# Will this change to a Trainium2 kernel pass its check?

The kernel runs 3 model parts in a row (tinystar, lstm, stablelm) on the 8 cores of one Trainium2 chip. It is written with Tile and Bass and kept as a source tree under src/, which a build step joins into one file. The check builds it, runs it in the instruction-level simulator with the race detector on, and compares the outputs with a reference. The source before the change passes.

## The change

~~~diff
--- a/src/common/norm.py
+++ b/src/common/norm.py
@@ -1,18 +1,17 @@
 from src.common.types import P, Act, Alu
-def stats(s, c, chunks, p, eps):
-    nc = s.lanes.nc
+def stats(s, chunks, p, eps):
     for i, x in enumerate(chunks):
-        s.dve.mark(nc.vector.bn_stats(p.st[:, i, :], x))
-    finish_stats(s, c, p, eps)
-def finish_stats(s, c, p, eps):
+        s.dve.mark(s.lanes.nc.vector.bn_stats(p.st[:, i, :], x))
+    finish_stats(s, p, eps)
+def finish_stats(s, p, eps):
     nc = s.lanes.nc
     s.dve.wait_self()
     s.dve.mark(nc.vector.bn_aggr(p.mv[:], p.st[:]))
     s.dve.wait_self()
-    n = s.dve.mark(nc.vector.tensor_scalar(p.rstd[:], p.mv[:, 1:2], eps, None, Alu.add))
-    s.pool.wait(s.dve, n)
-    n = s.pool.mark(nc.gpsimd.tensor_tensor(p.rstd[:], p.rstd[:], c.minus_half[:], Alu.pow))
-    s.dve.wait(s.pool, n)
+    s.dve.mark(nc.vector.tensor_scalar(p.rstd[:], p.mv[:, 1:2], eps, None, Alu.add))
+    s.done(s.dve, p.st, p.mv, p.rstd)
+def power(lanes, c, p):
+    lanes.nc.gpsimd.tensor_tensor(p.rstd[:], p.rstd[:], c.minus_half[:], Alu.pow)
 def centre(s, out, x, p):
     return s.dve.mark(s.lanes.nc.vector.tensor_scalar(out, x, p.mv[:, 0:1], p.rstd[:, 0:1], Alu.subtract, Alu.mult))
 def turn(s, c, bank, ps, tiles, ready):
--- a/src/duet.py
+++ b/src/duet.py
@@ -1,3 +1,4 @@
+from src.common import norm
 from src.common.order import Section
 from src.lstm import cell, project, start, steps
 from src.stablelm import attend, heads, load, output
@@ -26,10 +27,11 @@
         return lambda s: project.pair(s, self.arena, self.c, self.ls, i, 7)
     def first_rows(self, s):
         project.first_rows(s, self.arena, self.c, self.ls, 6)
-    def normed(self, s):
-        ready = heads.statistics(s, self.c, self.sl)
-        heads.turned(s, self.arena, self.c, self.sl, ready)
+    def statistics(self, s):
+        heads.statistics(s, self.sl)
         load.own_input(s, self.c, self.sl, self.own[4])
+    def turned(self, s):
+        heads.turned(s, self.arena, self.c, self.sl)
     def qkv(self, part):
         return lambda s: heads.project(s, self.arena, self.c, self.sl, part)
     def spread(self, s):
@@ -40,8 +42,8 @@
             (self.second_drive, self.own_inputs(0), self.turn(2), self.by_step(2), self.by_step(3), self.pump(1)),
             (self.own_inputs(1), self.drive(1, range(4)), self.turn(2), self.pump(1)),
             (self.project(0), self.first_rows, self.turn(2), self.by_step(4), self.pump(1)),
-            (self.by_step(5), self.own_inputs(2), self.drive(2, range(4)), self.turn(2), self.pump(1)),
-            (self.normed, self.by_step(6), self.turn(2), self.pump(1)),
+            (self.by_step(5), self.own_inputs(2), self.drive(2, range(4)), self.statistics, self.turn(2), self.pump(1)),
+            (self.turned, self.by_step(6), self.turn(2), self.pump(1)),
             (self.by_step(7), self.own_inputs(3), self.drive(3, range(4)), self.qkv(0), self.pump(1)),
             (self.qkv(1), self.project(1), self.turn(1), self.pump(1)),
             (self.spread, self.project(2), self.turn(2), self.pump(1)),
@@ -56,14 +58,19 @@
             steps.run(lanes, arena, c, ls, n, self.exchange, pieces)
             if n == 2:
                 self.exchange.gather(sl.x[:], ls.first[:])
+            if n == 3:
+                norm.power(lanes, c, sl)
+            if n == 5:
+                lanes.nc.gpsimd.memset(sl.qx[:], 0.0)
         with Section(lanes, "last_rows") as s:
             self.keys.turn(s, 32 - self.keys.next)
             self.stream.pump(s, len(self.stream.loads) - self.stream.sent)
             self.project(3)(s)
+        for px in sl.px:
+            lanes.nc.gpsimd.memset(px[:], 0.0)
         send_outputs()
         with Section(lanes, "decode") as s:
             d = attend.Decode(s, arena, c, sl)
-            d.prepare()
             for g in range(4):
                 d.scores(g)
             for g in range(4):
--- a/src/schedule.py
+++ b/src/schedule.py
@@ -21,7 +21,7 @@
     keys = stablelm_load.cache(sl.keys, ins["stablelm_k_past"])
     values = stablelm_load.cache(sl.values, ins["stablelm_v_past"])
     w_q, w_k, w_v, w_o = stablelm_load.weights(ins, sl)
-    return [*first, *second[:3], *keys[:2], *second[3:], *lstm_load.loads(ins, c, ls), w_q, w_k, w_v, *keys[2:], *values[:4],
+    return [*first, *second[:3], *keys[:2], *second[3:9], w_q, w_k, *second[9:], w_v, *lstm_load.loads(ins, c, ls), *keys[2:], *values[:4],
             w_o, *values[4:]]
 def run(tc, ins, outs):
     nc = tc.nc
--- a/src/stablelm/attend.py
+++ b/src/stablelm/attend.py
@@ -5,13 +5,6 @@
     def __init__(self, s, arena, c, p):
         self.s, self.nc, self.arena, self.c, self.p = s, s.lanes.nc, arena, c, p
         self.scored, self.turned, self.weighed, self.spreads, self.mixed, self.taken = ({} for _ in range(6))
-    def prepare(self):
-        s, p = self.s, self.p
-        for px in p.px:
-            s.pool.wait_self()
-            s.pool.mark(self.nc.gpsimd.memset(px[:], 0.0))
-        self.cleared = s.pool.n
-        s.done(s.pool, *p.px)
     def scores(self, g):
         s, nc, p = self.s, self.nc, self.p
         ps = self.arena.bank(g)
@@ -56,7 +49,6 @@
         s.dve.mark(nc.vector.tensor_scalar(p.weights[:, g, :], p.weights[:, g, :], col(4), None, Alu.mult))
         s.dve.mark(nc.vector.tensor_tensor(col(5), col(2), col(4), Alu.mult))
         s.dve.wait_self()
-        s.dve.wait(s.pool, self.cleared)
         src = p.weights[:, g, :].rearrange("p (r s k) -> p r s k", r=2, s=2)
         out = p.px[g][:].rearrange("p b r (h s) -> p h r s b", s=2)
         for h in range(HEADS):
--- a/src/stablelm/heads.py
+++ b/src/stablelm/heads.py
@@ -1,14 +1,15 @@
 from src.common import norm
 from src.common.types import P, Act, Alu, Axis
 from src.stablelm.config import BATCH, E, EPS, GROUPS, HALF, HEADS, KT, OWN, PER, ROT
-def statistics(s, c, p):
+def halves(p):
     x = p.x[:].rearrange("b r n -> b (r n)")
-    norm.stats(s, c, [x[:, h * 512:(h + 1) * 512] for h in range(2)], p, EPS)
-    s.done(s.pool, p.rstd, c.minus_half)
-    ready = [norm.centre(s, p.xn[:, h * 512:(h + 1) * 512], x[:, h * 512:(h + 1) * 512], p) for h in range(2)]
-    s.done(s.dve, p.st, p.mv, p.rstd, p.xn, p.x)
-    return ready
-def turned(s, arena, c, p, ready):
+    return [x[:, h * 512:(h + 1) * 512] for h in range(2)]
+def statistics(s, p):
+    norm.stats(s, halves(p), p, EPS)
+    s.done(s.dve, p.x)
+def turned(s, arena, c, p):
+    ready = [norm.centre(s, p.xn[:, h * 512:(h + 1) * 512], x, p) for h, x in enumerate(halves(p))]
+    s.done(s.dve, p.mv, p.rstd, p.xn, p.x)
     for h, lane in enumerate((s.dve, s.act)):
         ps = arena.bank16(6 + h)
         n = norm.turn(s, c, 6 + h, ps, [p.xn[:, k * P:(k + 1) * P] for k in range(4 * h, 4 * h + 4)], ready[h])
@@ -72,8 +73,6 @@
     return k
 def spread(s, arena, c, p, ready):
     nc = s.lanes.nc
-    n = s.pool.mark(nc.gpsimd.memset(p.qx[:], 0.0))
-    s.done(s.pool, p.qx)
     s.pe.wait(s.act, ready)
     for u, (lane, do) in enumerate(((s.dve, nc.vector.tensor_copy), (s.act, nc.scalar.copy))):
         ps = arena.bank16(6 + u)
@@ -82,7 +81,6 @@
             last = nc.tensor.transpose(ps[:, i * P:(i + 1) * P], p.qd[:, 2 * u + i, :], c.ident[:])
         k = s.pe.mark(last)
         lane.wait(s.pe, k)
-        lane.wait(s.pool, n)
         src = ps[:, 0:2 * P].rearrange("p (h b) -> p h b", b=BATCH)
         out = p.qx[:].rearrange("p b (h s) -> p s h b", s=2)
         for t in range(2):
--- a/src/tinystar/attend.py
+++ b/src/tinystar/attend.py
@@ -1,45 +1,50 @@
 from src.common.order import Section
 from src.common.types import P, Act, Alu, Axis
 from src.tinystar.config import E, GROUPS, JT, PER, ROWS, upper
+PASS = (0, 2, 1, 3)
 class Attend:
     def __init__(self, s, arena, c, p, l):
         self.s, self.nc, self.arena, self.c, self.p, self.l = s, s.lanes.nc, arena, c, p, l
-        self.scored, self.topped, self.based, self.turned, self.weighed, self.mixed, self.ended = ({} for _ in range(7))
+        self.scored, self.topped, self.based, self.turned, self.weighed, self.mixed = ({} for _ in range(6))
+        self.rowed, self.inverted, self.ended = ({} for _ in range(3))
+        self.order = [(g, m) for g in range(GROUPS) for m in PASS]
         self.chunks = []
     def keys(self):
         s, nc, p, kvall = self.s, self.nc, self.p, self.p.kvall[self.l]
         by_tile = lambda rows: kvall[rows].rearrange("p r (j i) -> p j r i", i=16)
         out = lambda t, rows, j: t[rows, j:j + 4, :].rearrange("p j (r i) -> p j r i", i=16)
         low, high = slice(0, E), slice(E, P)
-        for j in (0, 4):
-            self.keyed = s.act.mark(nc.scalar.copy(out(p.kt, low, j), by_tile(low)[:, j:j + 4]))
-            n = s.pool.mark(nc.gpsimd.tensor_copy(out(p.vrow, high, j), by_tile(high)[:, j:j + 4]))
-        s.done(s.pool, p.vrow, kvall)
-        s.done(s.act, p.kt, kvall)
-        s.pe.wait(s.pool, n)
+        for t, rows in ((p.kt, low), (p.vrow, high)):
+            for j in (0, 4):
+                n = s.act.mark(nc.scalar.copy(out(t, rows, j), by_tile(rows)[:, j:j + 4]))
+            if t is p.kt:
+                self.keyed = n
+        s.done(s.act, p.kt, p.vrow, kvall)
+        s.pe.wait(s.act, n)
         ps = self.arena.bank16(7)
         for j in range(JT):
             last = nc.tensor.transpose(ps[:, j * E:(j + 1) * E], p.vrow[high, j, :], self.c.ident[high, high])
         n = s.pe.mark(last)
         s.act.wait(s.pe, n)
         self.valued = s.act.mark(nc.scalar.copy(p.vt[:, :, 0:E], ps[:, 0:JT * E].rearrange("p (j e) -> p j e", e=E)))
-    def score(self, g, m):
-        s, nc, p, n = self.s, self.nc, self.p, 4 * g + m
+    def score(self, n):
+        s, nc, p, (g, m) = self.s, self.nc, self.p, self.order[n]
         if n >= 2:
             s.pe.wait(s.dve, self.topped[n - 2])
         lhs = p.qt[0:E, g, m * P:(m + 1) * P]
         keys = p.kvall[self.l][0:E].rearrange("p r (j i) -> p j r i", i=16)
         nj = 2 * m + 2
         for b in range(0, nj, 4):
-            tiles = min(4, nj - b)
-            out, last = self.arena.bank(2 * (n % 2) + b // 4), b + 4 >= nj
+            tiles, last = min(4, nj - b), b + 4 >= nj
+            out = self.arena.bank(b // 4 if m > 1 else 2)
             nc.tensor.matmul(out[:, 0:tiles * P], lhsT=lhs, rhs=keys[:, b:b + tiles], start=True, stop=not last)
         self.scored[n] = s.pe.mark(nc.tensor.matmul(out[:, (tiles - 2) * P:tiles * P], lhsT=self.c.ident[:], rhs=p.mask[:], start=False, stop=True))
-    def top(self, g, m):
-        s, n = self.s, 4 * g + m
+    def top(self, n):
+        s, (g, m) = self.s, self.order[n]
         s.dve.wait(s.pe, self.scored[n])
-        ps = self.arena.bank(2 * (n % 2), 2)[:, 0:(2 * m + 2) * P]
-        self.topped[n] = s.dve.mark(self.nc.vector.reduce_max(self.p.top[:, n:n + 1], ps, axis=Axis.X, negate=True))
+        ps = self.arena.bank(0, 2) if m > 1 else self.arena.bank(2)
+        col = self.p.top[:, 4 * g + m:4 * g + m + 1]
+        self.topped[n] = s.dve.mark(self.nc.vector.reduce_max(col, ps[:, 0:(2 * m + 2) * P], axis=Axis.X, negate=True))
     def chunk(self):
         n = len(self.chunks)
         if n >= 2:
@@ -82,39 +87,66 @@
             if g >= 2:
                 s.pe.wait(s.dve, self.ended[g - 2])
         first = j // 2 * P
-        out = self.arena.bank(6 + g % 2)[:, first:]
+        out = self.arena.bank(6 + g % 2)[0:E + 1, first:]
         self.mixed[g, j] = s.pe.mark(self.nc.tensor.matmul(out, lhsT=p.vt[:, j, :], rhs=p.pt[n % 4][:, 0:512 - first], start=j == 0,
                                                            stop=j == JT - 1, skip_group_check=True))
-    def end(self, g):
+    def invert(self, g):
         s, nc, p = self.s, self.nc, self.p
-        ps, inv = self.arena.bank(6 + g % 2), p.inv[g % 2]
-        s.dve.wait(s.pe, self.mixed[g, JT - 1])
-        s.dve.mark(nc.vector.reciprocal(inv[:], ps[E:P, :]))
+        s.act.wait(s.pe, self.mixed[g, JT - 1])
+        n = s.act.mark(nc.scalar.copy(p.sums[E:E + 1, :], self.arena.bank(6 + g % 2)[E:E + 1, :]))
+        s.pe.wait(s.act, n)
+        if g:
+            s.pe.wait(s.dve, self.inverted[g - 1])
+        ps = self.arena.bank(3)[:, 0:4]
+        for m in range(4):
+            last = nc.tensor.matmul(ps[:, m:m + 1], lhsT=p.sums[E:E + 1, m * P:(m + 1) * P], rhs=p.one[E:E + 1, :], start=m == 0, stop=m == 3,
+                                    skip_group_check=True)
+        n = s.pe.mark(last)
+        s.dve.wait(s.pe, n)
+        self.inverted[g] = s.dve.mark(nc.vector.reciprocal(p.inv[:], ps))
+        if g:
+            s.dve.wait(s.pe, self.rowed[g - 1])
         s.dve.wait_self()
+        for m in range(4):
+            n = s.dve.mark(nc.vector.tensor_scalar(p.diag[:, m, :], self.c.ident[:], p.inv[:, m:m + 1], None, Alu.mult))
+        self.diagonal = n
+    def divide(self, g):
+        s, nc, p = self.s, self.nc, self.p
+        ps = self.arena.bank(6 + g % 2)
+        s.pe.wait(s.dve, self.diagonal)
+        for m in range(4):
+            last = nc.tensor.matmul(ps[E:P, m * P:(m + 1) * P], lhsT=p.ones[:], rhs=p.diag[:, m, :], start=m == 0, stop=m == 3, skip_group_check=True)
+        self.rowed[g] = s.pe.mark(last)
+        s.act.wait(s.pe, self.rowed[g])
+        if g:
+            s.act.wait(s.dve, self.ended[g - 1])
+        s.dve.wait(s.act, s.act.mark(nc.scalar.copy(p.wide[:], ps[E:P, :])))
         view = lambda t: t.rearrange("p (m h i) -> p h m i", h=PER, i=ROWS)
         heads = [upper(4 * g + h) for h in range(PER)]
         for u in sorted({u for u, _ in heads}):
             h0, n = [u for u, _ in heads].index(u), sum(v == u for v, _ in heads)
             k = heads[h0][1]
-            out = p.mix[u * E:(u + 1) * E, k:k + n, :].rearrange("p k (m i) -> p k m i", i=ROWS)
             for i in range(n):
-                self.ended[g] = s.dve.mark(nc.vector.tensor_tensor(out[:, i], view(ps[0:E, :])[:, h0 + i], view(inv[:])[:, h0 + i], Alu.mult))
+                out = p.mix[u * E:(u + 1) * E, k + i, :].rearrange("p (m i) -> p m i", i=ROWS)
+                s.dve.mark(nc.vector.tensor_tensor(out, view(ps[0:E, :])[:, h0 + i], view(p.wide[:])[:, h0 + i], Alu.mult))
+        self.ended[g] = s.dve.n
     def finish(self):
         s, p, (b01, b23, b45, b67) = self.s, self.p, self.arena.pairs
         s.done(s.pe, p.qt, p.kt, p.kvall[self.l], p.vrow, p.vt, p.top, p.mask, p.maskt, self.c.ident, *p.pt, b01, b23, b45, b67)
-        s.done(s.act, p.vt, *p.pt, b45, b67)
-        s.done(s.dve, p.qt, p.mix, p.top, *p.inv, b01, b23, b45, b67)
+        s.done(s.pe, p.sums, p.one, p.ones, p.diag)
+        s.done(s.act, p.vt, p.sums, p.wide, *p.pt, b45, b67)
+        s.done(s.dve, p.qt, p.mix, p.top, p.inv, p.diag, p.wide, b01, b23, b45, b67)
 def run(lanes, arena, c, p, l, stream, loads):
     with Section(lanes, f"attend{l}") as s:
         a = Attend(s, arena, c, p, l)
-        a.score(0, 0)
+        a.score(0)
         s.sp.wait(s.pe, a.scored[0])
         stream.pump(s, loads)
-        a.top(0, 0)
-        for m in range(1, 4):
-            a.score(0, m)
-            a.top(0, m)
-            if m == 1:
+        a.top(0)
+        for n in range(1, 4):
+            a.score(n)
+            a.top(n)
+            if n == 1:
                 a.keys()
         a.base(0)
         for g in range(GROUPS):
@@ -123,12 +155,17 @@
                 a.weigh(g, j)
                 if j:
                     a.mix(g, j - 1)
+                if j == 1 and g:
+                    a.invert(g - 1)
+                if j == 3 and g:
+                    a.divide(g - 1)
                 if j % 2 and g + 1 < GROUPS:
-                    a.score(g + 1, j // 2)
-                    a.top(g + 1, j // 2)
+                    a.score(4 * (g + 1) + j // 2)
+                    a.top(4 * (g + 1) + j // 2)
             if g + 1 < GROUPS:
                 a.base(g + 1)
             a.mix(g, JT - 1)
-            a.end(g)
+        a.invert(GROUPS - 1)
+        a.divide(GROUPS - 1)
         a.finish()
 
--- a/src/tinystar/ffn.py
+++ b/src/tinystar/ffn.py
@@ -42,16 +42,18 @@
     return groups
 def run(lanes, arena, c, p, l, stream, loads):
     pairs = arena.pairs
-    with Section(lanes, f"ffn{l}") as s:
+    with Section(lanes, f"out{l}") as s:
         w_o = p.slots.take()
         residual(s, arena, c, p, l, p.mix, [w_o], 0, lambda k: None)
         p.slots.free(s, w_o)
-        s.done(s.pe, p.mix)
         stream.pump(s, loads[0])
-        norm.finish_stats(s, c, p, EPS)
+        norm.finish_stats(s, p, EPS)
+        s.done(s.pe, p.mix, p.rows[l], c.ones, pairs[1])
+        s.done(s.dve, pairs[1], *p.x)
+    norm.power(lanes, c, p)
+    with Section(lanes, f"ffn{l}") as s:
         tiles = normed(s, arena, c, p, l, G_M, B_M)
         s.done(s.dve, p.mv, p.xn)
-        s.done(s.pool, p.rstd, c.minus_half)
         ups = [p.slots.take() for _ in range(4)]
         groups = up(s, arena, p, l, ups, tiles)
         s.done(s.pe, p.ht, p.xn, pairs[0], pairs[2], pairs[3])
@@ -63,5 +65,6 @@
         residual(s, arena, c, p, l, p.hid, downs, D, lambda k: s.pe.wait(s.act, groups[k // 4]))
         p.slots.free(s, *downs)
         s.done(s.pe, p.hid, p.rows[l], pairs[1], c.ident, c.ones)
-        s.done(s.dve, p.st, p.rstd, p.ht, p.vec[l], pairs[1], pairs[3], *p.x)
+        norm.finish_stats(s, p, EPS)
+        s.done(s.dve, p.ht, p.vec[l], pairs[1], pairs[3], *p.x)
 
--- a/src/tinystar/layers.py
+++ b/src/tinystar/layers.py
@@ -1,12 +1,14 @@
 from src.tinystar import attend, ffn, project, start
 from src.tinystar.config import LAYERS
 def run(lanes, arena, c, p, stream, exchange, ins):
-    start.run(lanes, arena, c, p, stream, ins)
+    gap, vectors = start.run(lanes, arena, c, p, stream, ins)
     for l in range(LAYERS):
         project.run(lanes, arena, c, p, l)
         exchange.gather(p.kvall[l][:], p.kv[:])
         if l == 0:
+            start.later(lanes, arena, c, p, ins, gap, vectors)
+        attend.run(lanes, arena, c, p, l, stream, (7, 8)[l])
+        if l == 0:
             start.second_vectors(lanes, arena, c, p)
-        attend.run(lanes, arena, c, p, l, stream, (7, 6)[l])
-        ffn.run(lanes, arena, c, p, l, stream, ((1, 4, 2), (1, 1, 13))[l])
+        ffn.run(lanes, arena, c, p, l, stream, ((1, 4, 2), (1, 2, 8))[l])
 
--- a/src/tinystar/plan.py
+++ b/src/tinystar/plan.py
@@ -16,13 +16,18 @@
         self.kt = act.take("ts_kt", [E + 1, JT, P], BF16)
         self.kv = act.take("ts_kv", [P, P], BF16)
         self.vrow = act.take("ts_vrow", [P, JT, P], BF16)
-        self.vt = act.take("ts_vt", [P, JT, P], BF16)
+        self.vt = act.take("ts_vt", [P, JT, E + 1], BF16)
         self.st = act.take("ts_st", [P, 2, 6], F32)
         self.mv = act.take("ts_mv", [P, 2], F32)
         self.rstd = act.take("ts_rstd", [P, 1], F32)
         self.top = act.take("ts_top", [P, 12], BF16)
         self.pt = [act.take(f"ts_pt{i}", [P, 512], BF16) for i in range(4)]
-        self.inv = [act.take(f"ts_inv{i}", [E, 512], F32) for i in range(2)]
+        self.sums = act.take("ts_sums", [E + 1, 512], F32)
+        self.one = act.take("ts_one", [E + 1, 1], F32)
+        self.ones = act.take("ts_ones", [P, E], BF16)
+        self.inv = act.take("ts_inv", [P, 4], F32)
+        self.diag = act.take("ts_diag", [P, 4, P], BF16)
+        self.wide = act.take("ts_wide", [E, 512], F32)
         self.mix = act.take("ts_mix", [P, KT, P], BF16)
         self.hid = act.take("ts_hid", [P, FFN // P, P], BF16)
         const = arena.region("const", skip=2048)
--- a/src/tinystar/project.py
+++ b/src/tinystar/project.py
@@ -1,7 +1,7 @@
 from src.common import norm
 from src.common.order import Section
 from src.common.types import P, Act, Alu
-from src.tinystar.config import B_A, B_KV, B_Q, D, E, EPS, G_A, HALF, HEADS, KT, PER, ROWS, SCALE
+from src.tinystar.config import B_A, B_KV, B_Q, D, E, G_A, HALF, HEADS, KT, PER, ROWS, SCALE
 def normed(s, arena, c, p, l, gain, bias):
     vec = p.vec[l]
     ready = norm.centre(s, p.xn[:, 0:HALF], p.x[0][:], p)
@@ -48,14 +48,10 @@
     s.done(s.dve, p.qt, p.vec[l])
     s.done(s.act, p.qt, p.vec[l])
 def run(lanes, arena, c, p, l):
+    norm.power(lanes, c, p)
     with Section(lanes, f"project{l}") as s:
-        if l == 0:
-            norm.stats(s, c, [x[:] for x in p.x], p, EPS)
-        else:
-            norm.finish_stats(s, c, p, EPS)
         tiles = normed(s, arena, c, p, l, G_A, B_A)
-        s.done(s.dve, p.st, p.mv, p.xn, *p.x)
-        s.done(s.pool, p.rstd, c.minus_half)
+        s.done(s.dve, p.mv, p.xn, *p.x)
         keys_values(s, arena, p, l, tiles)
         s.done(s.pe, p.xn, c.ident)
         queries(s, arena, p, l, p.slots.take(), tiles)
--- a/src/tinystar/start.py
+++ b/src/tinystar/start.py
@@ -1,14 +1,18 @@
+from src.common import norm
 from src.common.order import Section
 from src.common.types import F32, P, Alu
 from src.tinystar import load
-from src.tinystar.config import E, HALF, LAYERS, NEG, ROWS
+from src.tinystar.config import E, EPS, HALF, LAYERS, NEG, ROWS
+def constants(nc, p, gap):
+    for g in range(P // ROWS):
+        nc.gpsimd.iota(gap[ROWS * g:ROWS * (g + 1), :], [[-128, 2], [-1, 8], [-8, 16]], base=0, channel_multiplier=8,
+                       allow_small_or_imprecise_dtypes=True)
+    nc.gpsimd.memset(p.vt[:, :, E:E + 1], 1.0)
+    nc.gpsimd.memset(p.one[E:E + 1, :], 1.0)
+    nc.gpsimd.memset(p.ones[:], 1.0)
+    nc.gpsimd.memset(p.kt[E:E + 1, :, :], 1.0)
 def masks(s, arena, c, p, gap):
     nc = s.lanes.nc
-    for g in range(P // ROWS):
-        s.pool.wait_self()
-        n = s.pool.mark(nc.gpsimd.iota(gap[ROWS * g:ROWS * (g + 1), :], [[-128, 2], [-1, 8], [-8, 16]], base=0, channel_multiplier=8,
-                                       allow_small_or_imprecise_dtypes=True))
-    s.dve.wait(s.pool, n)
     s.dve.mark(nc.vector.tensor_scalar(gap[:], gap[:], c.core[:, 0:1], 0.0, Alu.add, Alu.is_ge))
     s.dve.wait_self()
     n = s.dve.mark(nc.vector.tensor_scalar(p.mask[:], gap[:], 1.0, -NEG, Alu.subtract, Alu.mult))
@@ -19,7 +23,6 @@
     n = s.pe.mark(last)
     s.act.wait(s.pe, n)
     s.act.mark(nc.scalar.copy(p.maskt[:].rearrange("p j n -> p (j n)"), ps))
-    s.done(s.pool, gap)
     s.done(s.dve, gap, p.mask, c.core)
     s.done(s.act, p.maskt, arena.pairs[3])
     s.done(s.pe, arena.pairs[3])
@@ -34,16 +37,19 @@
         s.dve.wait(tokens, tokens.n)
         for h in range(2):
             s.dve.mark(nc.vector.tensor_copy(p.x[h][:], p.xn[:, h * HALF:(h + 1) * HALF]))
+        s.dve.wait_self()
+        norm.stats(s, [x[:] for x in p.x], p, EPS)
         s.done(s.dve, p.xn, *p.x)
+        load.vector_columns(s, arena, c, p, 0, 4, vectors[0])
+        s.done(s.pe, arena.pairs[2], c.ident)
+        s.done(s.dve, arena.pairs[2])
+    return gap, vectors
+def later(lanes, arena, c, p, ins, gap, vectors):
+    constants(lanes.nc, p, gap)
+    with Section(lanes, "masks") as s:
         masks(s, arena, c, p, gap)
-        load.vector_columns(s, arena, c, p, 0, 4, vectors[0])
-        for ones in (p.vt[:, :, E:P], p.kt[E:E + 1, :, :]):
-            s.pool.wait_self()
-            s.pool.mark(nc.gpsimd.memset(ones, 1.0))
-        s.done(s.pool, p.vt, p.kt)
         load.vectors(s, ins, p, 1, vectors[1])
-        s.done(s.pe, arena.pairs[2], p.mask, c.ident)
-        s.done(s.dve, arena.pairs[2])
+        s.done(s.pe, p.mask, c.ident)
 def second_vectors(lanes, arena, c, p):
     with Section(lanes, "vectors") as s:
         load.vector_columns(s, arena, c, p, 1, 5, Arrived())
~~~

## Review

The change moves gpsimd work out of Section blocks and reshapes the tinystar attention tiles. How does Section in src/common/order.py reset its counters and treat s.done?

~~~text
$ cat -n src/common/order.py | sed -n '1,61p'
1	class Lane:
2	    def __init__(self, engine, sem):
3	        self.engine, self.sem, self.n, self.seen = engine, sem, 0, {}
4	    def mark(self, inst, by=1):
5	        inst.then_inc(self.sem, by)
6	        self.n += by
7	        return self.n
8	    def wait(self, other, n):
9	        if n > self.seen.get(other, 0):
10	            self.engine.wait_ge(other.sem, n)
11	            self.seen[other] = n
12	    def wait_self(self):
13	        self.wait(self, self.n)
14	class Lanes:
15	    def __init__(self, tc):
16	        nc = tc.nc
17	        self.tc, self.nc = tc, nc
18	        self.pe = Lane(nc.tensor, tc.alloc_semaphore("lane_pe"))
19	        self.act = Lane(nc.scalar, tc.alloc_semaphore("lane_act"))
20	        self.dve = Lane(nc.vector, tc.alloc_semaphore("lane_dve"))
21	        self.pool = Lane(nc.gpsimd, tc.alloc_semaphore("lane_pool"))
22	        self.sp = Lane(nc.sync, None)
23	        self.dmas = []
24	    def dma(self, name):
25	        lane = Lane(None, self.tc.alloc_semaphore(name))
26	        self.dmas.append(lane)
27	        return lane
28	class Section:
29	    def __init__(self, lanes, name):
30	        self.lanes, self.name, self.keys, self.credits, self.arrivals = lanes, name, {}, {}, {}
31	        self.pe, self.act, self.dve, self.pool, self.sp = lanes.pe, lanes.act, lanes.dve, lanes.pool, lanes.sp
32	    def _all(self):
33	        return [self.pe, self.act, self.dve, self.pool, self.sp, *self.lanes.dmas]
34	    def __enter__(self):
35	        for lane in self._all():
36	            lane.n, lane.seen = 0, {}
37	        self.guard = self.lanes.tc.tile_critical(name=self.name, done=self.keys)
38	        self.guard.__enter__()
39	        return self
40	    def done(self, lane, *tensors, at=None):
41	        self.keys.setdefault((lane.sem, lane.n if at is None else at), []).extend(t[:] for t in tensors)
42	    def give(self, what, lane, n=None):
43	        self.credits.setdefault(what, []).append((lane, lane.n if n is None else n))
44	    def claim(self, lane, *what):
45	        for one in what:
46	            for other, n in self.credits.pop(one, ()):
47	                lane.wait(other, n)
48	    def arrived(self, lane, tensor):
49	        if tensor.name in self.arrivals:
50	            lane.wait(*self.arrivals[tensor.name])
51	    def load(self, lane, out, in_, *tensors, engine=None):
52	        n = lane.mark((engine or self.lanes.nc.sync).dma_start(out=out, in_=in_), 16)
53	        if tensors:
54	            self.done(lane, *tensors)
55	        return n
56	    def __exit__(self, *args):
57	        if args[0] is None:
58	            for lane in self._all():
59	                if lane.n:
60	                    self.keys.setdefault((lane.sem, lane.n), [])
61	        return self.guard.__exit__(*args)
~~~

The tinystar tiles are placed in src/tinystar/plan.py. Which regions hold them, in which order are they taken, and at which sizes before the change?

~~~text
$ cat -n src/tinystar/plan.py | sed -n '1,36p'
1	from src.common.stream import Slots
2	from src.common.types import BF16, F32, P
3	from src.tinystar.config import B_Q, D, E, FFN, GROUPS, JT, KT, LAYERS, VECTORS
4	class Plan:
5	    def __init__(self, arena):
6	        act = arena.region("act")
7	        self.x = [act.take(f"ts_x{h}", [P, D // 2], F32) for h in range(2)]
8	        self.kvall = [act.take("ts_kvall0", [P, 8, P], BF16)]
9	        self.wkv = [act.take("ts_wkv0", [P, KT, P], BF16)]
10	        act = arena.region("act", skip=12 * 1024)
11	        self.kvall.append(act.take("ts_kvall1", [P, 8, P], BF16))
12	        self.wkv.append(act.take("ts_wkv1", [P, KT, P], BF16))
13	        self.xn = act.take("ts_xn", [P, D], BF16)
14	        self.ht = act.take("ts_ht", [P, KT, P], BF16)
15	        self.qt = act.take("ts_qt", [E + 1, GROUPS, 512], BF16)
16	        self.kt = act.take("ts_kt", [E + 1, JT, P], BF16)
17	        self.kv = act.take("ts_kv", [P, P], BF16)
18	        self.vrow = act.take("ts_vrow", [P, JT, P], BF16)
19	        self.vt = act.take("ts_vt", [P, JT, P], BF16)
20	        self.st = act.take("ts_st", [P, 2, 6], F32)
21	        self.mv = act.take("ts_mv", [P, 2], F32)
22	        self.rstd = act.take("ts_rstd", [P, 1], F32)
23	        self.top = act.take("ts_top", [P, 12], BF16)
24	        self.pt = [act.take(f"ts_pt{i}", [P, 512], BF16) for i in range(4)]
25	        self.inv = [act.take(f"ts_inv{i}", [E, 512], F32) for i in range(2)]
26	        self.mix = act.take("ts_mix", [P, KT, P], BF16)
27	        self.hid = act.take("ts_hid", [P, FFN // P, P], BF16)
28	        const = arena.region("const", skip=2048)
29	        self.mask = const.take("ts_mask", [P, 2 * P], BF16)
30	        self.maskt = const.take("ts_maskt", [P, 2, P], BF16)
31	        self.rows = [const.take(f"ts_rows{l}", [1, 2 * D], BF16) for l in range(LAYERS)]
32	        self.vrows = [const.take(f"ts_vrows{l}", [VECTORS - B_Q, P], BF16) for l in range(LAYERS)]
33	        self.vec16 = [const.take(f"ts_vec16{l}", [P, B_Q], BF16) for l in range(LAYERS)]
34	        self.vec = [const.take(f"ts_vec{l}", [P, VECTORS], F32) for l in range(LAYERS)]
35	        ring = arena.region("ring")
36	        self.slots = Slots([ring.take(f"ts_w{i}", [P, 6, D], BF16) for i in range(7)])
~~~

The results show per-section lane resets and a tile_critical with keys per semaphore count. In what order does src/schedule.py run models, sections, outputs and loads?

~~~text
$ cat -n src/schedule.py | sed -n '1,52p'
1	from src.common.arena import Arena
2	from src.common.consts import Consts
3	from src.common.exchange import Exchange
4	from src.common.order import Lanes, Section
5	from src.common.stream import Stream
6	from src.common.types import BF16, P
7	from src.duet import Duet
8	from src.lstm import load as lstm_load
9	from src.lstm.config import SEQS, STEPS
10	from src.lstm.plan import Plan as LstmPlan
11	from src.stablelm import load as stablelm_load
12	from src.stablelm.keys import Keys
13	from src.stablelm.plan import Plan as StablelmPlan
14	from src.tinystar import layers as tinystar
15	from src.tinystar import load as tinystar_load
16	from src.tinystar.config import D
17	from src.tinystar.plan import Plan as TinystarPlan
18	SENDS = 2 + STEPS + STEPS + 1 + 2 + 2 + 1
19	def all_loads(ins, c, ts, ls, sl):
20	    first, second = tinystar_load.loads(ins, ts, 0), tinystar_load.loads(ins, ts, 1)
21	    keys = stablelm_load.cache(sl.keys, ins["stablelm_k_past"])
22	    values = stablelm_load.cache(sl.values, ins["stablelm_v_past"])
23	    w_q, w_k, w_v, w_o = stablelm_load.weights(ins, sl)
24	    return [*first, *second[:3], *keys[:2], *second[3:], *lstm_load.loads(ins, c, ls), w_q, w_k, w_v, *keys[2:], *values[:4],
25	            w_o, *values[4:]]
26	def run(tc, ins, outs):
27	    nc = tc.nc
28	    arena, lanes = Arena(nc), Lanes(tc)
29	    ts, ls, sl = TinystarPlan(arena), LstmPlan(arena), StablelmPlan(arena)
30	    y0all = nc.dram_tensor("y0all", [P, 8, D], BF16)
31	    y1all = nc.dram_tensor("y1all", [SEQS, 8, STEPS * P], BF16)
32	    c = Consts(lanes, arena)
33	    stream = Stream(lanes)
34	    stream.add(all_loads(ins, c, ts, ls, sl))
35	    keys = Keys(lanes, arena, c, sl)
36	    buffers = [*(t[:] for t in (*ts.kvall, *ls.xt, *ls.state, sl.x, sl.mixall, sl.y2all)), y0all[:, :, :], y1all[:, :, :]]
37	    vectors = lanes.dma("sl_vectors")
38	    with Exchange(tc, SENDS, buffers) as exchange:
39	        tinystar.run(lanes, arena, c, ts, stream, exchange, ins)
40	        with Section(lanes, "sl_small") as s:
41	            stablelm_load.small(s, ins, sl, vectors)
42	        with Section(lanes, "sl_columns") as s:
43	            stablelm_load.columns(s, arena, c, sl, 4)
44	        def send_outputs():
45	            exchange.gather(y0all[:, :, :], ls.y0[:])
46	            exchange.gather(y1all[:, :, :], ls.y1[:].rearrange("b s u -> b (s u)"))
47	            nc.sync.dma_start(out=outs[0].rearrange("(i c) d -> i c d", c=8), in_=y0all[:, :, :])
48	            for n in range(STEPS):
49	                rows = outs[1][n * SEQS:(n + 1) * SEQS, :].rearrange("b (r u) -> b r u", u=P)
50	                nc.sync.dma_start(out=rows, in_=y1all[:, :, n * P:(n + 1) * P])
51	        Duet(lanes, arena, c, ls, sl, keys, stream, exchange).run(ts.x, send_outputs)
52	    nc.sync.dma_start(out=outs[2][:, :], in_=sl.y2all[:].rearrange("b r n -> b (r n)"))
~~~

The tinystar attention is the largest changed file. What do lines 74 to 133 of src/tinystar/attend.py hold for mix, end, finish and the run loop before the change?

~~~text
$ cat -n src/tinystar/attend.py | sed -n '74,133p'
74	        cols = 512 - j // 2 * P
75	        self.weighed[g, j] = s.act.mark(self.nc.scalar.activation(p.pt[n % 4][:, 0:cols], self.arena.bank(bank)[:, 0:cols], Act.Exp))
76	        self.chunks[-1] = (s.act, self.weighed[g, j])
77	    def mix(self, g, j):
78	        s, p, n = self.s, self.p, 8 * g + j
79	        s.pe.wait(s.act, self.weighed[g, j])
80	        if j == 0:
81	            s.pe.wait(s.act, self.valued)
82	            if g >= 2:
83	                s.pe.wait(s.dve, self.ended[g - 2])
84	        first = j // 2 * P
85	        out = self.arena.bank(6 + g % 2)[:, first:]
86	        self.mixed[g, j] = s.pe.mark(self.nc.tensor.matmul(out, lhsT=p.vt[:, j, :], rhs=p.pt[n % 4][:, 0:512 - first], start=j == 0,
87	                                                           stop=j == JT - 1, skip_group_check=True))
88	    def end(self, g):
89	        s, nc, p = self.s, self.nc, self.p
90	        ps, inv = self.arena.bank(6 + g % 2), p.inv[g % 2]
91	        s.dve.wait(s.pe, self.mixed[g, JT - 1])
92	        s.dve.mark(nc.vector.reciprocal(inv[:], ps[E:P, :]))
93	        s.dve.wait_self()
94	        view = lambda t: t.rearrange("p (m h i) -> p h m i", h=PER, i=ROWS)
95	        heads = [upper(4 * g + h) for h in range(PER)]
96	        for u in sorted({u for u, _ in heads}):
97	            h0, n = [u for u, _ in heads].index(u), sum(v == u for v, _ in heads)
98	            k = heads[h0][1]
99	            out = p.mix[u * E:(u + 1) * E, k:k + n, :].rearrange("p k (m i) -> p k m i", i=ROWS)
100	            for i in range(n):
101	                self.ended[g] = s.dve.mark(nc.vector.tensor_tensor(out[:, i], view(ps[0:E, :])[:, h0 + i], view(inv[:])[:, h0 + i], Alu.mult))
102	    def finish(self):
103	        s, p, (b01, b23, b45, b67) = self.s, self.p, self.arena.pairs
104	        s.done(s.pe, p.qt, p.kt, p.kvall[self.l], p.vrow, p.vt, p.top, p.mask, p.maskt, self.c.ident, *p.pt, b01, b23, b45, b67)
105	        s.done(s.act, p.vt, *p.pt, b45, b67)
106	        s.done(s.dve, p.qt, p.mix, p.top, *p.inv, b01, b23, b45, b67)
107	def run(lanes, arena, c, p, l, stream, loads):
108	    with Section(lanes, f"attend{l}") as s:
109	        a = Attend(s, arena, c, p, l)
110	        a.score(0, 0)
111	        s.sp.wait(s.pe, a.scored[0])
112	        stream.pump(s, loads)
113	        a.top(0, 0)
114	        for m in range(1, 4):
115	            a.score(0, m)
116	            a.top(0, m)
117	            if m == 1:
118	                a.keys()
119	        a.base(0)
120	        for g in range(GROUPS):
121	            for j in range(JT):
122	                a.turn(g, j)
123	                a.weigh(g, j)
124	                if j:
125	                    a.mix(g, j - 1)
126	                if j % 2 and g + 1 < GROUPS:
127	                    a.score(g + 1, j // 2)
128	                    a.top(g + 1, j // 2)
129	            if g + 1 < GROUPS:
130	                a.base(g + 1)
131	            a.mix(g, JT - 1)
132	            a.end(g)
133	        a.finish()
~~~

Hazards now named: moved loads blocking the queue, norm statistics lost between sections, PSUM banks 3, 6 and 7 in the new invert and divide, and raw gpsimd ordering. How does src/common/stream.py make a load wait and mark it complete?

~~~text
$ cat -n src/common/stream.py | sed -n '1,39p'
1	RING = 10
2	class Load:
3	    def __init__(self, tensor, *copies):
4	        self.tensor, self.copies = tensor, copies
5	class Slots:
6	    def __init__(self, tensors):
7	        self.tensors, self.put, self.got = tensors, 0, 0
8	    def free(self, s, *tensors):
9	        s.done(s.pe, *tensors)
10	        for t in tensors:
11	            s.give(t.name, s.pe)
12	    def load(self, view):
13	        self.put += 1
14	        t = self.tensors[(self.put - 1) % len(self.tensors)]
15	        return Load(t, (t[:], view))
16	    def halves(self, low, high):
17	        load = self.load(low)
18	        half = load.tensor.shape[0] // 2
19	        return Load(load.tensor, (load.tensor[0:half], low), (load.tensor[half:], high))
20	    def take(self):
21	        self.got += 1
22	        return self.tensors[(self.got - 1) % len(self.tensors)]
23	class Stream:
24	    def __init__(self, lanes):
25	        self.lanes = lanes
26	        self.rings = [lanes.dma(f"ring{i}") for i in range(RING)]
27	        self.loads, self.sent = [], 0
28	    def add(self, loads):
29	        self.loads += loads
30	    def pump(self, s, n=1):
31	        for load in self.loads[self.sent:self.sent + n]:
32	            lane = self.rings[self.sent % RING]
33	            s.sp.wait(lane, lane.n)
34	            s.claim(s.sp, load.tensor.name)
35	            for out, in_ in load.copies:
36	                s.load(lane, out, in_)
37	            s.done(lane, load.tensor)
38	            s.arrivals[load.tensor.name] = (lane, lane.n)
39	            self.sent += 1
~~~

The third model places its tiles in src/stablelm/plan.py. Which regions hold w_q, w_k and w_v, and which tiles of another model may lie on the same bytes?

~~~text
$ cat -n src/stablelm/plan.py | sed -n '1,49p'
1	from src.common.types import BF16, F32, P
2	from src.stablelm.config import BATCH, CHUNK, GROUPS, HALF, HEADS, KT, OWN, PER, ROT, RUN
3	KB = 1024
4	VALUES = (("ring", 18 * KB), ("ring", 27 * KB), ("ring", 36 * KB), ("ring", 45 * KB), ("raw", 0), ("raw", 8 * KB), ("ring", 54 * KB), ("ring", 0))
5	class Plan:
6	    def __init__(self, arena):
7	        const = arena.region("const", skip=14 * KB + 512)
8	        self.rows = const.take("sl_rows", [2 * KT, P], BF16)
9	        self.vec = const.take("sl_vec", [P, 2 * KT], F32)
10	        self.bias = const.take("sl_bias", [1, 3 * OWN], BF16)
11	        self.cs16 = const.take("sl_cs16", [P, 4, ROT], BF16)
12	        self.cs = const.take("sl_cs", [P, 4, ROT], F32)
13	        self.stack = const.take("sl_stack", [P, OWN // HEADS], BF16)
14	        self.place = const.take("sl_place", [P, PER], F32)
15	        self.quarter = const.take("sl_quarter", [P, GROUPS], F32)
16	        raw = arena.region("raw")
17	        self.w = [raw.take(f"sl_w{n}", [P, KT, OWN], BF16) for n in "qk"]
18	        self.w.append(arena.region("ring", skip=54 * KB).take("sl_wv", [P, KT, OWN], BF16))
19	        self.w_o = arena.region("ring", skip=9 * KB).take("sl_w_o", [P, KT, OWN], BF16)
20	        keys = arena.region("keys")
21	        self.keys = [keys.take(f"sl_k{i}", [P, CHUNK, RUN], BF16) for i in range(BATCH // CHUNK)]
22	        self.values = [arena.region(name, skip=skip).take(f"sl_v{i}", [P, CHUNK, RUN], BF16) for i, (name, skip) in enumerate(VALUES)]
23	        early = arena.region("act")
24	        self.x = early.take("sl_x", [P, 8, P], BF16)
25	        self.xown = early.take("sl_xown", [P, OWN], BF16)
26	        self.st = early.take("sl_st", [P, 2, 6], F32)
27	        self.mv = early.take("sl_mv", [P, 2], F32)
28	        self.rstd = early.take("sl_rstd", [P, 1], F32)
29	        self.stat = early.take("sl_stat", [P, 8, GROUPS], F32)
30	        early = arena.region("act", skip=3 * KB)
31	        self.qkv = early.take("sl_qkv", [P, 3 * OWN], F32)
32	        self.rot = early.take("sl_rot", [P, 2, 8 * 2 * ROT], F32)
33	        self.qd = early.take("sl_qd", [P, HEADS, P], BF16)
34	        self.qx = early.take("sl_qx", [P, BATCH, 8], BF16)
35	        self.xn = arena.region("act", skip=43904).take("sl_xn", [P, HALF], BF16)
36	        late = arena.region("act", skip=12 * KB)
37	        self.turned = late.take("sl_turned", [P, GROUPS, P], F32)
38	        self.weights = late.take("sl_weights", [P, GROUPS, P], BF16)
39	        self.px = [late.take(f"sl_px{g}", [P, PER, 2, 8], BF16) for g in range(GROUPS)]
40	        self.y2all = late.take("sl_y2all", [P, 8, OWN], BF16)
41	        self.ht = arena.region("act", skip=26112).take("sl_ht", [P, KT, P], BF16)
42	        late = arena.region("act", skip=26112)
43	        self.m1 = late.take("sl_m1", [P, HEADS, P], BF16)
44	        self.mix32 = late.take("sl_mix32", [P, OWN], F32)
45	        self.mixb = late.take("sl_mixb", [P, OWN], BF16)
46	        self.mixt = [late.take(f"sl_mixt{i}", [P, 2, P // 2], BF16) for i in range(2)]
47	        self.y2 = late.take("sl_y2", [P, OWN], BF16)
48	        self.conv = late.take("sl_conv", [P, 2, P], F32)
49	        self.mixall = late.take("sl_mixall", [P, 8, 2, P], BF16)
~~~

The change slices second[3:9] and second[9:] of the tinystar loads. Which entries does loads in src/tinystar/load.py return, and in which order?

~~~text
$ cat -n src/tinystar/load.py | sed -n '1,46p'
1	import concourse.bass as bass
2	from src.common.stream import Load
3	from src.common.types import P, Alu
4	from src.tinystar.config import B_A, B_KV, B_M, B_Q, B_UP, D, E, G_A, G_M, HEADS, KT, SCALE
5	def first(s, ins, c, p, lane):
6	    view = ins["tinystar_x"].rearrange("(i c) d -> i c d", c=8)[:, bass.ds(c.pid, 1), :]
7	    return s.load(lane, p.xn[:], view.rearrange("i c d -> i (c d)"), p.xn)
8	def key_value_weights(ins, p, l):
9	    view = lambda name: ins[name][l, :, :].rearrange("(p k) n -> p k n", k=KT)
10	    return Load(p.wkv[l], (p.wkv[l][:, :, 0:E], view("tinystar_w_k")), (p.wkv[l][:, :, E:P], view("tinystar_w_v")))
11	def vectors(s, ins, p, l, lane):
12	    act = s.lanes.nc.scalar
13	    load = lambda out, in_: s.load(lane, out, in_, engine=act)
14	    for at, name in ((G_A, "g_a"), (B_A, "b_a"), (G_M, "g_m"), (B_M, "b_m")):
15	        load(p.vec16[l][:, at:at + KT], ins["tinystar_" + name][l, :].rearrange("(p k) -> p k", k=KT))
16	    load(p.vec16[l][:, B_UP:B_Q].rearrange("p (b k) -> p b k", k=KT), ins["tinystar_b_up"][l, :].rearrange("(b p k) -> p b k", p=P, k=KT))
17	    heads = ins["tinystar_b_q"][l, :].rearrange("(h e) -> h e", e=E)
18	    for h, name in enumerate(("b_k", "b_v")):
19	        cols = slice(h * E, (h + 1) * E)
20	        load(p.vrows[l][0:HEADS, cols], heads)
21	        load(p.vrows[l][HEADS:HEADS + 1, cols], ins["tinystar_" + name][l:l + 1, :])
22	    for h, name in enumerate(("b_o", "b_down")):
23	        load(p.rows[l][0:1, h * D:(h + 1) * D], ins["tinystar_" + name][l:l + 1, :])
24	    s.done(lane, p.vrows[l], p.rows[l], p.vec16[l])
25	def vector_columns(s, arena, c, p, l, bank, lane):
26	    nc = s.lanes.nc
27	    n = HEADS + 1
28	    ps = arena.bank16(bank)[:, 0:n]
29	    s.pe.wait(lane, lane.n)
30	    k = s.pe.mark(nc.tensor.transpose(ps, p.vrows[l][:], c.ident[0:n, 0:n]))
31	    s.done(s.pe, p.vrows[l])
32	    s.dve.wait(lane, lane.n)
33	    s.dve.mark(nc.vector.tensor_copy(p.vec[l][:, 0:B_Q], p.vec16[l][:]))
34	    s.dve.wait(s.pe, k)
35	    s.dve.mark(nc.vector.tensor_scalar(p.vec[l][:, B_Q:B_KV], ps[:, 0:HEADS], SCALE, None, Alu.mult))
36	    s.dve.mark(nc.vector.tensor_copy(p.vec[l][:, B_KV:B_KV + 1], ps[:, HEADS:n]))
37	    s.done(s.dve, p.vec[l], p.vec16[l])
38	def blocks(ins, p, l):
39	    view = lambda name: ins[name][l, :, :].rearrange("(p k) n -> p k n", k=KT)
40	    up = view("tinystar_w_up")
41	    down = ins["tinystar_w_down"][l, :, :].rearrange("(b p k) n -> b p k n", p=P, k=KT)
42	    w_o = ins["tinystar_w_o"][l, :, :].rearrange("(u k e) n -> u e k n", u=2, e=E)
43	    loads = [p.slots.load(view("tinystar_w_q")), p.slots.halves(w_o[0], w_o[1])]
44	    return loads + [p.slots.load(up[:, :, b * D:(b + 1) * D]) for b in range(4)] + [p.slots.load(down[b]) for b in range(4)]
45	def loads(ins, p, l):
46	    return [key_value_weights(ins, p, l), *blocks(ins, p, l)]
~~~

src/common/stream.py claims by tensor name only, so a load into sl_wv at ring byte 54 KB makes no claim on ts_w6 in the same section. At which points does src/tinystar/ffn.py pump loads and free slots?

~~~text
$ cat -n src/tinystar/ffn.py | sed -n '1,66p'
1	from src.common import norm
2	from src.common.order import Section
3	from src.common.types import P, Act, Alu
4	from src.tinystar.config import B_M, B_UP, D, EPS, FFN, G_M, HALF, KT
5	from src.tinystar.project import normed
6	UP_BANKS = (4, 5, 0, 1, 4, 5)
7	def residual(s, arena, c, p, l, lhs, weights, row, ready):
8	    nc, n = s.lanes.nc, 6 * len(weights)
9	    for h in range(2):
10	        cols, out = slice(h * HALF, (h + 1) * HALF), arena.bank(2 + h)[:, 0:HALF]
11	        for k in range(n):
12	            ready(k)
13	            s.arrived(s.pe, weights[k // 6])
14	            nc.tensor.matmul(out, lhsT=lhs[:, k, :], rhs=weights[k // 6][:, k % 6, cols], start=k == 0, stop=False)
15	        bias = p.rows[l][:, row + cols.start:row + cols.stop]
16	        m = s.pe.mark(nc.tensor.matmul(out, lhsT=c.ones[:, 0:P], rhs=bias, start=False, stop=True))
17	        s.dve.wait(s.pe, m)
18	        s.dve.mark(nc.vector.tensor_tensor(p.x[h][:], p.x[h][:], out, Alu.add))
19	        s.dve.wait_self()
20	        s.dve.mark(nc.vector.bn_stats(p.st[:, h, :], p.x[h][:]))
21	def up(s, arena, p, l, weights, tiles):
22	    nc, groups = s.lanes.nc, []
23	    for g, bank in enumerate(UP_BANKS):
24	        if g >= 4:
25	            s.pe.wait(s.act, groups[g - 4])
26	        for i in range(4):
27	            t = 4 * g + i
28	            w = weights[t // 6][:, :, t % 6::6]
29	            for k in range(KT):
30	                s.pe.wait(*tiles[k])
31	                last = nc.tensor.matmul(arena.bank(bank)[:, i * P:(i + 1) * P], lhsT=w[:, k, :], rhs=p.ht[:, k, :], start=k == 0, stop=k == KT - 1)
32	            if i == 3 or t % 6 == 5:
33	                n = s.pe.mark(last)
34	            if t % 6 == 5:
35	                p.slots.free(s, weights[t // 6])
36	        s.act.wait(s.pe, n)
37	        for i in range(4):
38	            t = 4 * g + i
39	            n = s.act.mark(nc.scalar.activation(p.hid[:, t, :], arena.bank(bank)[:, i * P:(i + 1) * P], Act.Gelu_apprx_tanh,
40	                                                bias=p.vec[l][:, B_UP + t:B_UP + t + 1]))
41	        groups.append(n)
42	    return groups
43	def run(lanes, arena, c, p, l, stream, loads):
44	    pairs = arena.pairs
45	    with Section(lanes, f"ffn{l}") as s:
46	        w_o = p.slots.take()
47	        residual(s, arena, c, p, l, p.mix, [w_o], 0, lambda k: None)
48	        p.slots.free(s, w_o)
49	        s.done(s.pe, p.mix)
50	        stream.pump(s, loads[0])
51	        norm.finish_stats(s, c, p, EPS)
52	        tiles = normed(s, arena, c, p, l, G_M, B_M)
53	        s.done(s.dve, p.mv, p.xn)
54	        s.done(s.pool, p.rstd, c.minus_half)
55	        ups = [p.slots.take() for _ in range(4)]
56	        groups = up(s, arena, p, l, ups, tiles)
57	        s.done(s.pe, p.ht, p.xn, pairs[0], pairs[2], pairs[3])
58	        s.done(s.act, p.ht, p.hid, p.vec[l], pairs[0], pairs[2], pairs[3])
59	        stream.pump(s, loads[1])
60	        s.sp.wait(s.pe, s.pe.n)
61	        stream.pump(s, loads[2])
62	        downs = [p.slots.take() for _ in range(4)]
63	        residual(s, arena, c, p, l, p.hid, downs, D, lambda k: s.pe.wait(s.act, groups[k // 4]))
64	        p.slots.free(s, *downs)
65	        s.done(s.pe, p.hid, p.rows[l], pairs[1], c.ident, c.ones)
66	        s.done(s.dve, p.st, p.rstd, p.ht, p.vec[l], pairs[1], pairs[3], *p.x)
~~~

The pumped counts need a start: src/tinystar/start.py runs before the layers. How many loads does it pump, and which sections does it open?

~~~text
$ cat -n src/tinystar/start.py | sed -n '1,53p'
1	from src.common.order import Section
2	from src.common.types import F32, P, Alu
3	from src.tinystar import load
4	from src.tinystar.config import E, HALF, LAYERS, NEG, ROWS
5	def masks(s, arena, c, p, gap):
6	    nc = s.lanes.nc
7	    for g in range(P // ROWS):
8	        s.pool.wait_self()
9	        n = s.pool.mark(nc.gpsimd.iota(gap[ROWS * g:ROWS * (g + 1), :], [[-128, 2], [-1, 8], [-8, 16]], base=0, channel_multiplier=8,
10	                                       allow_small_or_imprecise_dtypes=True))
11	    s.dve.wait(s.pool, n)
12	    s.dve.mark(nc.vector.tensor_scalar(gap[:], gap[:], c.core[:, 0:1], 0.0, Alu.add, Alu.is_ge))
13	    s.dve.wait_self()
14	    n = s.dve.mark(nc.vector.tensor_scalar(p.mask[:], gap[:], 1.0, -NEG, Alu.subtract, Alu.mult))
15	    s.pe.wait(s.dve, n)
16	    ps = arena.bank16(6)[:, 0:2 * P]
17	    for j in range(2):
18	        last = nc.tensor.transpose(ps[:, j * P:(j + 1) * P], p.mask[:, j * P:(j + 1) * P], c.ident[:])
19	    n = s.pe.mark(last)
20	    s.act.wait(s.pe, n)
21	    s.act.mark(nc.scalar.copy(p.maskt[:].rearrange("p j n -> p (j n)"), ps))
22	    s.done(s.pool, gap)
23	    s.done(s.dve, gap, p.mask, c.core)
24	    s.done(s.act, p.maskt, arena.pairs[3])
25	    s.done(s.pe, arena.pairs[3])
26	def run(lanes, arena, c, p, stream, ins):
27	    nc = lanes.nc
28	    gap = arena.region("act", skip=36 * 1024).take("gap", [P, 2 * P], F32)
29	    tokens, vectors = lanes.dma("tokens"), [lanes.dma(f"vectors{l}") for l in range(LAYERS)]
30	    with Section(lanes, "start") as s:
31	        load.first(s, ins, c, p, tokens)
32	        stream.pump(s, 2)
33	        load.vectors(s, ins, p, 0, vectors[0])
34	        s.dve.wait(tokens, tokens.n)
35	        for h in range(2):
36	            s.dve.mark(nc.vector.tensor_copy(p.x[h][:], p.xn[:, h * HALF:(h + 1) * HALF]))
37	        s.done(s.dve, p.xn, *p.x)
38	        masks(s, arena, c, p, gap)
39	        load.vector_columns(s, arena, c, p, 0, 4, vectors[0])
40	        for ones in (p.vt[:, :, E:P], p.kt[E:E + 1, :, :]):
41	            s.pool.wait_self()
42	            s.pool.mark(nc.gpsimd.memset(ones, 1.0))
43	        s.done(s.pool, p.vt, p.kt)
44	        load.vectors(s, ins, p, 1, vectors[1])
45	        s.done(s.pe, arena.pairs[2], p.mask, c.ident)
46	        s.done(s.dve, arena.pairs[2])
47	def second_vectors(lanes, arena, c, p):
48	    with Section(lanes, "vectors") as s:
49	        load.vector_columns(s, arena, c, p, 1, 5, Arrived())
50	        s.done(s.pe, arena.pairs[2], c.ident)
51	        s.done(s.dve, arena.pairs[2])
52	class Arrived:
53	    n = 0
~~~

The docs folder may state the rules of critical sections and done keys in prose. Which pages and lines in docs mention critical sections?

~~~text
$ grep -rnE critical docs
(library or docs, not printed)
~~~

The grep in docs pointed to programming-models/02-tile.md lines 118 to 155 for critical sections and done keys. What does a section wait for at entry against raw instructions before it?

~~~text
$ cat -n docs/trainium-docs/programming-models/02-tile.md | sed -n '114,174p'
(library or docs, not printed)
~~~

By the docs page, in a section with done= the kernel has to order the instructions of the body among themselves; for tensors that alloc_sbuf_tensor_at put on shared bytes under different names, Tile keeps the order at the section's edges and in code outside it. Counting loads puts w_v at index 26, pumped in ffn1 before s.sp.wait, over ts_w6 at 54 KB, which holds up block 1. The extent of the overlap of sl_wv with ts_w6 needs the size of sl_wv, which uses KT and OWN of src/stablelm/config.py. Which values do KT and OWN have there?

~~~text
$ grep -rnE '^[A-Z_, ]+ = ' src
src/main.py:2:EIGHT = ("core_a", "core_b", "hbm")
src/tinystar/config.py:1:LAYERS = 2
src/tinystar/config.py:2:TOKENS, D, HEADS, E, FFN = 1024, 768, 12, 64, 3072
src/tinystar/config.py:3:KT = D // 128
src/tinystar/config.py:4:EPS = 1e-5
src/tinystar/config.py:5:SCALE = 0.125
src/tinystar/config.py:6:NEG = -1e30
src/tinystar/config.py:7:JT = 8
src/tinystar/config.py:8:HALF = D // 2
src/tinystar/config.py:9:GROUPS, PER = 3, 4
src/tinystar/config.py:10:ROWS = 32
src/tinystar/config.py:11:G_A, B_A, G_M, B_M, B_UP, B_Q, B_KV = 0, 6, 12, 18, 24, 48, 60
src/tinystar/config.py:12:VECTORS = 61
src/tinystar/ffn.py:6:UP_BANKS = (4, 5, 0, 1, 4, 5)
src/schedule.py:18:SENDS = 2 + STEPS + STEPS + 1 + 2 + 2 + 1
src/common/arena.py:2:KB = 1024
src/common/arena.py:3:SIZES = {F32: 4, BF16: 2, U8: 1}
src/common/arena.py:4:REGIONS = {
src/common/arena.py:11:END = 160 * KB + 47616
src/common/stream.py:1:RING = 10
src/common/types.py:4:CORES = 8
src/common/types.py:5:P = 128
src/common/types.py:6:GROUPS = [list(range(CORES))]
src/lstm/config.py:1:STEPS, SEQS, HID = 8, 96, 1024
src/lstm/config.py:2:KT = HID // 128
src/lstm/config.py:3:FT = 6
src/lstm/config.py:4:FIRST_I, PER = 32, 12
src/lstm/config.py:5:GATES = (0, 1, 3, 2)
src/lstm/config.py:6:IN, FORGET, OUT, CELL = range(4)
src/lstm/config.py:7:PITCH = 256
src/lstm/config.py:8:EARLY = 4
src/build.py:13:SRC = Path(__file__).resolve().parent
src/build.py:14:NAME = (SRC / "NAME").read_text().strip()
src/build.py:15:FUNCS = (ast.FunctionDef, ast.AsyncFunctionDef, ast.Lambda)
src/build.py:16:COMPS = (ast.ListComp, ast.SetComp, ast.DictComp, ast.GeneratorExp)
src/build.py:155:LOADED = {}
src/stablelm/config.py:1:BATCH, D, HEADS, E, PAST = 128, 2048, 4, 64, 128
src/stablelm/config.py:2:HALF = D // 2
src/stablelm/config.py:3:KT = D // 128
src/stablelm/config.py:4:OWN = HEADS * E
(49 lines in all)
~~~

The lines show sl_wv is 16*256*2=8192 bytes at ring 54 KB, on ts_w6. Does the check report the sl_wv load over ts_w6 in ffn1 as a data race?

## Verdict

1. The change reorders the loads in schedule.py line 24 and sets the ffn1 pumps to (1, 2, 8). Pumps 2 + 7 + 1 + 4 + 2 + 8 + 1 = 25 precede ffn1's loads[1], so it sends indices 25 (last down block, ts_w5) and 26 (w_v).
2. sl_wv takes 16 * 256 * 2 = 8192 bytes at ring 54 KB (stablelm/plan.py line 18). ts_w6 is at 6 * 9216 = 54 KB; slot order gives it to layer 1's second up block.
3. Before, loads[1] was the last down block alone; w_v followed ffn.py line 60, which waits for all of up on PE.
4. Now w_v goes out before line 60. Stream.pump claims by name, and nothing is given under sl_wv; the claim of ts_w5 covers the first up block only. Ring lane 6 has count 0 in ffn1. Inside the body of ffn1 the order is left to the kernel. PE can still read ts_w6: this should fire.
5. Attention: bank 3 and bank 6/7 reuse, sums, diag and wide are closed by inverted, rowed, diagonal and ended waits.
6. The statistics and rstd are keyed on dve in finish_stats; the power is a raw gpsimd instruction outside the sections, ordered by Tile at their edges.
7. Open: matmul partition checks, and the qx and px memsets' later users; both weigh less than step 4.

Forecast: data race.

## The check

~~~text
tile_stack_tinystar_lstm_stablelm.py: 32 modules, 1438 lines
E   concourse.bass_interp.WorkerRaceCondition: Worker process crashed during simulation: 1 (exit code 1), 2 (exit code 1), 3 (exit code 1), 4 (exit code 1), 5 (exit code 1), 6 (exit code 1), 7 (exit code 1), 8 (exit code 1)
E   Worker 1 raised bass_rust.RaceCondition: Single-core race (core 0)
E   WRITE(timed_kernel/sl_wv_188) without proper synchronization with prior op READ(timed_kernel/ts_w6_139) which is PE instruction #663, but this WRITE is only synchronized with PE instructions through #662. The current op is SDMA packets on HWDGE queue of SP (qSPDynamicHW) engines 0,1,2,3,4,5,6,7,8,9,10,11,12,13,14,15 (#32 on engine 0).
E   Prior Instruction I-1685 :  PE Matmult wait:S[ring7]>=32 out=[dt.float32@banks45_set+768:[[1024, 128], [1, 128]]] in=[dt.bfloat16@timed_kernel/ts_ht_101_set:[[768, 128], [1, 128]], dt.bfloat16@timed_kernel/ts_w6_139_set:[[4608, 128], [6, 128]]] start_tensor_calc=True stop_tensor_calc=False tile_size=(128, 128) tile_position=(0, 0)  layer=timed_kernel
E   Current Instruction I-1822 :  SP DMACopy wait:S[ring7]>=32 out=[dt.bfloat16@timed_kernel/sl_wv_188_set:[[4096, 128], [256, 16], [1, 256]]] in=[dt.bfloat16@stablelm_w_v_set:[[1024, 32], [32768, 16], [1, 1024]]] queue=qSPDynamicHW mode=Copy oob_is_err=True cce_op=AluOpType.bypass single_packet=False dst_dge_shape=(262144, 4, 512, 16, 1048576, 32, 0, 1) ant_dge_precooked=False  update:S[ring6]+=16 layer=timed_kernel
E   Prior READ AP: PhysicalAccessPattern(ap=[[4608, 128], [6, 128]], offset=0, dtype=dt.bfloat16, dynamic_ap_info=None, memref='timed_kernel/ts_w6_139', memsetref='timed_kernel/ts_w6_139_set', shape_register=None, bass_ap=None)
E   Current WRITE AP: PhysicalAccessPattern(ap=[[16384, 32], [256, 16], [4096, 4], [1, 256]], offset=0, dtype=dt.bfloat16, dynamic_ap_info=None, memref='timed_kernel/sl_wv_188', memsetref='timed_kernel/sl_wv_188_set', shape_register=None, bass_ap=None)
E   Shadow view of prior READ:795
E   Shadow view of current WRITE:918
E   Prior Instruction Traceback:
E     File "test_sim_stack_tinystar_lstm_stablelm.py", line 1161, in test_tile_stack_tinystar_lstm_stablelm
E       _rtest()
E     File "test_sim_stack_tinystar_lstm_stablelm.py", line 867, in test_tile_stack_tinystar_lstm_stablelm
E       _ret = tile_stack_tinystar_lstm_stablelm_kernel(tc, ins, outs)
E     File "src/main.py:9, in tile_stack_tinystar_lstm_stablelm_kernel
E       schedule__run(tc, ins, outs)
E     File "src/schedule.py:39, in schedule__run
E       tinystar_layers__run(lanes, arena, c, ts, stream, exchange, ins)
E     File "src/tinystar/layers.py:13, in tinystar_layers__run
E       tinystar_ffn__run(lanes, arena, c, p, l, stream, ((1, 4, 2), (1, 2, 8))[l])
E     File "src/tinystar/ffn.py:58, in tinystar_ffn__run
E       groups = tinystar_ffn__up(s, arena, p, l, ups, tiles)
E     File "src/tinystar/ffn.py:31, in tinystar_ffn__up
E       last = nc.tensor.matmul(arena.bank(bank)[:, i * common_types__P:(i + 1) * common_types__P], lhsT=w[:, k, :], rhs=p.ht[:, k, :], start=k == 0, stop=k == tinystar_config__KT - 1)
E   Current Instruction Traceback:
E     File "test_sim_stack_tinystar_lstm_stablelm.py", line 1161, in test_tile_stack_tinystar_lstm_stablelm
E       _rtest()
E     File "test_sim_stack_tinystar_lstm_stablelm.py", line 867, in test_tile_stack_tinystar_lstm_stablelm
E       _ret = tile_stack_tinystar_lstm_stablelm_kernel(tc, ins, outs)
E     File "src/main.py:9, in tile_stack_tinystar_lstm_stablelm_kernel
E       schedule__run(tc, ins, outs)
E     File "src/schedule.py:39, in schedule__run
E       tinystar_layers__run(lanes, arena, c, ts, stream, exchange, ins)
E     File "src/tinystar/layers.py:13, in tinystar_layers__run
E       tinystar_ffn__run(lanes, arena, c, p, l, stream, ((1, 4, 2), (1, 2, 8))[l])
E     File "src/tinystar/ffn.py:61, in tinystar_ffn__run
E       stream.pump(s, loads[1])
E     File "src/common/stream.py:36, in pump
E       s.load(lane, out, in_)
E     File "src/common/order.py:52, in load
E       n = lane.mark((engine or self.lanes.nc.sync).dma_start(out=out, in_=in_), 16)
E   caused by RuntimeError: in instruction I-1822: OpDebugInfo(OpDebugInfoData { op_name: None, tensorizer_id: None, filename: Some("tile_stack_tinystar_lstm_stablelm.py"), lineno: Some(101), bass_funcname: Some("common_order__Section.load"), kernel_name: Some("test_tile_stack_tinystar_lstm_stablelm:timed_kernel"), 
E   (The other workers' errors are in this exception's `raised`, and on stderr.)
1 failed
~~~

## Finding the cause

The check raised a RaceCondition: the write of sl_wv_188 is synchronized with PE through instruction 662, while PE instruction 663 reads ts_w6. Which exact lines does the changed src/tinystar/layers.py hold for the pump counts?

~~~text
$ cat -n src/tinystar/layers.py | sed -n '1,14p'
1	from src.tinystar import attend, ffn, project, start
2	from src.tinystar.config import LAYERS
3	def run(lanes, arena, c, p, stream, exchange, ins):
4	    gap, vectors = start.run(lanes, arena, c, p, stream, ins)
5	    for l in range(LAYERS):
6	        project.run(lanes, arena, c, p, l)
7	        exchange.gather(p.kvall[l][:], p.kv[:])
8	        if l == 0:
9	            start.later(lanes, arena, c, p, ins, gap, vectors)
10	        attend.run(lanes, arena, c, p, l, stream, (7, 8)[l])
11	        if l == 0:
12	            start.second_vectors(lanes, arena, c, p)
13	        ffn.run(lanes, arena, c, p, l, stream, ((1, 4, 2), (1, 2, 8))[l])
~~~

In the changed src/tinystar/ffn.py, which lines hold the pump of loads[1], the wait of SP on PE and the pump of loads[2]?

~~~text
$ cat -n src/tinystar/ffn.py | sed -n '43,70p'
43	def run(lanes, arena, c, p, l, stream, loads):
44	    pairs = arena.pairs
45	    with Section(lanes, f"out{l}") as s:
46	        w_o = p.slots.take()
47	        residual(s, arena, c, p, l, p.mix, [w_o], 0, lambda k: None)
48	        p.slots.free(s, w_o)
49	        stream.pump(s, loads[0])
50	        norm.finish_stats(s, p, EPS)
51	        s.done(s.pe, p.mix, p.rows[l], c.ones, pairs[1])
52	        s.done(s.dve, pairs[1], *p.x)
53	    norm.power(lanes, c, p)
54	    with Section(lanes, f"ffn{l}") as s:
55	        tiles = normed(s, arena, c, p, l, G_M, B_M)
56	        s.done(s.dve, p.mv, p.xn)
57	        ups = [p.slots.take() for _ in range(4)]
58	        groups = up(s, arena, p, l, ups, tiles)
59	        s.done(s.pe, p.ht, p.xn, pairs[0], pairs[2], pairs[3])
60	        s.done(s.act, p.ht, p.hid, p.vec[l], pairs[0], pairs[2], pairs[3])
61	        stream.pump(s, loads[1])
62	        s.sp.wait(s.pe, s.pe.n)
63	        stream.pump(s, loads[2])
64	        downs = [p.slots.take() for _ in range(4)]
65	        residual(s, arena, c, p, l, p.hid, downs, D, lambda k: s.pe.wait(s.act, groups[k // 4]))
66	        p.slots.free(s, *downs)
67	        s.done(s.pe, p.hid, p.rows[l], pairs[1], c.ident, c.ones)
68	        norm.finish_stats(s, p, EPS)
69	        s.done(s.dve, p.ht, p.vec[l], pairs[1], pairs[3], *p.x)
~~~

Line 61 of ffn.py pumps loads[1] ahead of the SP wait on line 62, and layers.py line 13 gives layer 1 the counts (1, 2, 8). Does the check pass once w_v moves behind that wait with the same total of loads?

The message names the write of sl_wv against PE instruction 663, a read of ts_w6 that nothing orders before it. Both tiles lie at ring byte 54 KB. After 24 loads in earlier pumps and one in out1, loads[1] of ffn1 sends load 25 into ts_w5 and load 26, w_v. Load 25 claims ts_w5, so SP waits for PE's first up block, instruction 662. w_v finds no credit under sl_wv in Stream.pump and may start while PE reads the second up block, instruction 663 on. The wait of SP for all of up, ffn.py line 62, comes after it. The change set this off with the counts (1, 2, 8) on line 13 of layers.py, which, with src/schedule.py's new load order, place w_v ahead of that wait.

~~~diff
--- a/src/tinystar/layers.py
+++ b/src/tinystar/layers.py
@@ -10,5 +10,5 @@
         attend.run(lanes, arena, c, p, l, stream, (7, 8)[l])
         if l == 0:
             start.second_vectors(lanes, arena, c, p)
-        ffn.run(lanes, arena, c, p, l, stream, ((1, 4, 2), (1, 2, 8))[l])
+        ffn.run(lanes, arena, c, p, l, stream, ((1, 4, 2), (1, 1, 9))[l])
 
~~~

The race between sl_wv and ts_w6 should go away, since w_v and the eight lstm loads then follow SP's wait for the last up matmul. The sum of loads sent in ffn1 stays 10. The check likely passes, unless a later part that this run did not reach fails.

~~~text
tile_stack_tinystar_lstm_stablelm.py: 32 modules, 1438 lines
Relative error of output 0 in the simulator: 4.693e-03
Relative error of output 1 in the simulator: 4.932e-03
Relative error of output 2 in the simulator: 6.082e-03
1 passed
~~~

## Why

In src/tinystar/layers.py, the counts (1, 2, 8), with src/schedule.py's new load order, made loads[1] of ffn1 send two loads: the last down block into ts_w5, then w_v into sl_wv. Both sl_wv and ts_w6 start at ring byte 54 KB, and ts_w6 held layer 1's second up block. Stream.pump claims by tensor name and found no credit under sl_wv, adding no wait for the reads of ts_w6; SP's wait for all of up came later. The check raised RaceCondition: the write of sl_wv was synchronized with PE only through instruction 662, while instruction 663 read ts_w6. Changing only the counts to (1, 1, 9) put w_v behind that wait, and the check passed.

In these runs, w_v over ts_w6 raced when sent ahead of ffn1's SP wait for the up matmuls and held when sent behind it.

Read before the verdict: src/common/order.py:1-61, src/tinystar/plan.py:1-36, src/schedule.py:1-52, src/tinystar/attend.py:74-133, src/common/stream.py:1-39, src/stablelm/plan.py:1-49, src/tinystar/load.py:1-46, src/tinystar/ffn.py:1-66, src/tinystar/start.py:1-53, docs/trainium-docs/programming-models/02-tile.md:114-174.
